# Will this change to a Trainium2 kernel pass its check?

The kernel runs 3 model parts in a row (pe, gru, lumina) on the 8 cores of one Trainium2 chip. It is written with Tile and Bass and kept as a source tree under src/, which a build step joins into one file. The check builds it, runs it in the instruction-level simulator with the race detector on, and compares the outputs with a reference. The source before the change passes.

## The change

~~~diff
--- a/src/lumina/bound.py
+++ b/src/lumina/bound.py
@@ -3,7 +3,7 @@
 ALU = mybir.AluOpType
 AX = mybir.AxisListType
 PER_SQUARE = c.SCALE * c.HEAD / 2 * (1 + 1 / 64)
-LIMIT = -21.5 / PER_SQUARE
+LIMIT = 21.5 / PER_SQUARE
 def squares(nc, t, s, stream, tk):
     v = nc.vector
     for ticket in tk["lg"]:
--- a/src/lumina/mlp.py
+++ b/src/lumina/mlp.py
@@ -35,7 +35,7 @@
         s.pd.up(last)
 def store(nc, a, t, s, u, n):
     eng = nc.vector if n == 1 else nc.scalar
-    s.pd.wait(eng, n + 1)
+    s.pd.wait(eng, s.pd.count())
     out = t[f"lps{u}"][:, 512 * n : 512 * n + 512]
     s.sent.up(nc.vector.tensor_copy(out, a.bank(4 + n)) if n == 1 else nc.scalar.copy(out, a.bank(4 + n)))
 def reduce(nc, a, t, k, s, u):
--- a/src/lumina/sections.py
+++ b/src/lumina/sections.py
@@ -92,16 +92,17 @@
             mlp.silu(nc, a, t, s, i, 5)
             mlp.multiply(nc, a, t, s, i, 5)
         close(nc, a, s, done, "dve act pe", [(s.hd, [0, 1, "lsg", "lhid"])])
-def second_down(tc, a, t, k, stream, tk):
+def second_down(tc, a, t, k, stream, tk, blocks):
     nc = tc.nc
-    s = Sems(tc, "lq", own="sent fin", pe="pd")
+    s = Sems(tc, f"lq{blocks[0]}", own="sent fin", pe="pd")
     done = {}
     a.used.clear()
-    with tc.tile_critical(name="lumina_mlp_2", done=done):
-        for n in mlp.BLOCKS:
+    with tc.tile_critical(name=f"lumina_mlp_2_{blocks[0]}", done=done):
+        for n in blocks:
             mlp.down(nc, a, t, s, stream, tk, 1, n)
             mlp.store(nc, a, t, s, 1, n)
-        warm(nc, a, t, 8)
+        if blocks[-1] == mlp.BLOCKS[-1]:
+            warm(nc, a, t, 8)
         close(nc, a, s, done, "dve act pe", [(s.sent, ["lps1"])])
 def finish(tc, a, t, k, u):
     nc = tc.nc
--- a/src/pe/attention.py
+++ b/src/pe/attention.py
@@ -8,7 +8,7 @@
 AX = mybir.AxisListType
 BLOCKS = (0, 256, 512, 768, 1024)
 Q, PER = 256, 5
-FLOOR, UNSAFE = 2.0**-60, 2.0**40
+FLOOR, UNSAFE = 2.0**-60, 2.0**-58
 def head(h):
     return slice(64 * h, 64 * h + 64)
 def pair_of(n):
--- a/src/schedule.py
+++ b/src/schedule.py
@@ -66,8 +66,9 @@
     here = pid == 0, pid_act == 0
     sums(0, lambda: sections.first_tile(tc, a, t, k, stream, tk))
     sections.second_tile(tc, a, t, k, stream, tk)
+    sections.second_down(tc, a, t, k, stream, tk, (0, 1))
     l_out.send(tc, t, 0, lambda: sections.finish(tc, a, t, k, 0))
-    sums(1, lambda: sections.second_down(tc, a, t, k, stream, tk))
+    sums(1, lambda: sections.second_down(tc, a, t, k, stream, tk, (2,)))
     l_out.send(tc, t, 1, lambda: sections.finish(tc, a, t, k, 1))
     for u in range(2):
         l_out.store(nc, t, outs[2], u, here)
~~~

## Review

The hunk in src/lumina/mlp.py replaces the fixed wait n + 1 in store by s.pd.count(), and the caller second_down is split by blocks. What do down, store and the code around them in this file increment, wait on and write, and which banks and blocks do they use?

~~~text
$ cat -n src/lumina/mlp.py | sed -n '1,60p'
1	from concourse import mybir
2	from src.lumina import config as c
3	AF = mybir.ActivationFunctionType
4	ALU = mybir.AluOpType
5	BLOCKS = range(3)
6	def hidden(nc, a, t, s, stream, tk, k, first=0):
7	    if k == 0:
8	        for ticket in tk["lw_gu"]:
9	            stream.need(nc.tensor, ticket)
10	    u, m = k // 4, k % 4
11	    s.sg.wait(nc.tensor, k - first - 1)
12	    s.hd.wait(nc.tensor, k - first - 1)
13	    for i, name in enumerate(("lw_gate", "lw_up")):
14	        out = a.bank(2 * (k % 2) + i, 128).rearrange("p (s i) -> p s i", s=8)
15	        for ch in range(c.K):
16	            last = nc.tensor.matmul(out, lhsT=t[name][:, ch, 128 * m : 128 * m + 128], rhs=t["lh2_all"][:, :, ch, 16 * u : 16 * u + 16], start=ch == 0, stop=ch == c.K - 1)
17	        s.pg.up(last)
18	def part(t, name, k):
19	    return t[name][:, k % 4, 128 * (k // 4) : 128 * (k // 4) + 128]
20	def silu(nc, a, t, s, k, first=0):
21	    s.pg.wait(nc.scalar, 2 * (k - first) + 1)
22	    s.sg.up(nc.scalar.activation(part(t, "lsg", k), a.bank(2 * (k % 2), 128), AF.Silu))
23	def multiply(nc, a, t, s, k, first=0):
24	    s.sg.wait(nc.vector, k - first + 1)
25	    s.pg.wait(nc.vector, 2 * (k - first) + 2)
26	    s.hd.up(nc.vector.tensor_tensor(out=part(t, "lhid", k), in0=a.bank(2 * (k % 2) + 1, 128), in1=part(t, "lsg", k), op=ALU.mult))
27	def down(nc, a, t, s, stream, tk, u, n, ms=range(4)):
28	    for ticket in tk["lw_down"]:
29	        stream.need(nc.tensor, ticket)
30	    for m in ms:
31	        if u == 0:
32	            s.hd.wait(nc.tensor, m + 1)
33	        last = nc.tensor.matmul(a.bank(4 + n), lhsT=part(t, "lhid", 4 * u + m), rhs=t["lw_down"][:, m, 512 * n : 512 * n + 512], start=m == 0, stop=m == 3)
34	    if m == 3:
35	        s.pd.up(last)
36	def store(nc, a, t, s, u, n):
37	    eng = nc.vector if n == 1 else nc.scalar
38	    s.pd.wait(eng, n + 1)
39	    out = t[f"lps{u}"][:, 512 * n : 512 * n + 512]
40	    s.sent.up(nc.vector.tensor_copy(out, a.bank(4 + n)) if n == 1 else nc.scalar.copy(out, a.bank(4 + n)))
41	def reduce(nc, a, t, k, s, u):
42	    pick = (k.pick0, k.pick1)[u]
43	    for g in range(4):
44	        last = nc.tensor.matmul(a.bank(2 * u, c.W, rows=slice(32 * g, 32 * g + 32)), lhsT=pick[:, 0:32], rhs=t[f"lpr{u}"][:, c.W * g : c.W * g + c.W], start=True, stop=True, skip_group_check=True)
45	    s.pr.up(last)
46	def finish(nc, a, t, s, u):
47	    v = nc.vector
48	    s.pr.wait(v, 1)
49	    s.yt.up(v.tensor_tensor(out=t["lt32"][:, :], in0=a.bank(2 * u, c.W), in1=t["mod5"][:, :], op=ALU.mult))
50	    s.yt.wait(v, 1)
51	    s.y.up(v.tensor_tensor(out=t[f"ly{u}"][:, :], in0=t["lxm"][:, :], in1=t["lt32"][:, :], op=ALU.add))
~~~

Lines 27-40 show that down raises pd once per block at m == 3 and that store waits on pd and writes lps{u} columns 512n from bank 4 + n. From the diff hunk in src/lumina/sections.py: where do the callers of down and store stand, in what order are they issued, and what does the close of each section wait on?

~~~text
$ cat -n src/lumina/sections.py | sed -n '50,125p'
50	def project(tc, a, t, k, ins, stream, tk):
51	    nc = tc.nc
52	    s = Sems(tc, "lo", own="ho fin", pe="pj fm ht", act="rl rp", dve="rb m4 xt xm st fi fo hs hr")
53	    done = {}
54	    a.used.clear()
55	    with tc.tile_critical(name="lumina_projection", done=done):
56	        proj.pair_up(nc, t, s)
57	        s.rb.wait(nc.sync, 1)
58	        tk |= load.mlp_down(nc, t, ins, stream)
59	        proj.project(nc, a, t, s, stream, tk)
60	        proj.add(nc, a, t, s, stream, tk)
61	        ln.stats(nc, t, s, t["lxm"][:, :])
62	        ln.mix(nc, a, t, k, s, 2)
63	        ln.unmix(nc, a, t, s, 2)
64	        ln.rstd(nc, t, k, s)
65	        ln.normalize_second(nc, t, s)
66	        ln.transpose(nc, a, t, k, s, t["lh2"], 4, 3)
67	        ln.store(nc, a, t, s, t["lh2_own"][:, :, :], 4, 3)
68	        warm(nc, a, t, 20)
69	        close(nc, a, s, done, "dve pe act", [(s.ho, ["lh2_own"])])
70	def first_tile(tc, a, t, k, stream, tk):
71	    nc = tc.nc
72	    s = Sems(tc, "lm", own="sent hd fin", pe="pg pd", act="sg")
73	    done = {}
74	    a.used.clear()
75	    with tc.tile_critical(name="lumina_mlp_0", done=done):
76	        for i in range(5):
77	            mlp.hidden(nc, a, t, s, stream, tk, i)
78	            mlp.silu(nc, a, t, s, i)
79	            mlp.multiply(nc, a, t, s, i)
80	        for n in mlp.BLOCKS:
81	            mlp.down(nc, a, t, s, stream, tk, 0, n)
82	            mlp.store(nc, a, t, s, 0, n)
83	        close(nc, a, s, done, "dve act pe", [(s.sent, ["lps0"]), (s.hd, [0, 1, "lsg", "lhid"])])
84	def second_tile(tc, a, t, k, stream, tk):
85	    nc = tc.nc
86	    s = Sems(tc, "ln", own="hd fin", pe="pg", act="sg")
87	    done = {}
88	    a.used.clear()
89	    with tc.tile_critical(name="lumina_mlp_1", done=done):
90	        for i in range(5, 8):
91	            mlp.hidden(nc, a, t, s, stream, tk, i, 5)
92	            mlp.silu(nc, a, t, s, i, 5)
93	            mlp.multiply(nc, a, t, s, i, 5)
94	        close(nc, a, s, done, "dve act pe", [(s.hd, [0, 1, "lsg", "lhid"])])
95	def second_down(tc, a, t, k, stream, tk):
96	    nc = tc.nc
97	    s = Sems(tc, "lq", own="sent fin", pe="pd")
98	    done = {}
99	    a.used.clear()
100	    with tc.tile_critical(name="lumina_mlp_2", done=done):
101	        for n in mlp.BLOCKS:
102	            mlp.down(nc, a, t, s, stream, tk, 1, n)
103	            mlp.store(nc, a, t, s, 1, n)
104	        warm(nc, a, t, 8)
105	        close(nc, a, s, done, "dve act pe", [(s.sent, ["lps1"])])
106	def finish(tc, a, t, k, u):
107	    nc = tc.nc
108	    s = Sems(tc, f"lf{u}", own="y fin", pe="pr", dve="yt")
109	    done = {}
110	    a.used.clear()
111	    with tc.tile_critical(name=f"lumina_sum_{u}", done=done):
112	        mlp.reduce(nc, a, t, k, s, u)
113	        mlp.finish(nc, a, t, s, u)
114	        close(nc, a, s, done, "dve pe", [(s.y, [f"ly{u}"])])
~~~

Lines 70-105 show down and store alternating per block, each section with its own Sems object, and a close that names only lps1 for second_down. The class Sems is named at line 97. What does count return, and how do own, pe, act and dve semaphores get their numbers and bases, per prefix or shared?

~~~text
$ cat -n src/common/sems.py | sed -n '1,60p'
1	ENGINES = {"pe": "tensor", "act": "scalar", "dve": "vector", "pool": "gpsimd"}
2	class Sem:
3	    def __init__(self, tc, name):
4	        self.sem = tc.alloc_semaphore(name)
5	        self.n = self.base = 0
6	        self.seen = {}
7	    def rebase(self):
8	        self.base = self.n
9	        return self
10	    def count(self):
11	        return self.n - self.base
12	    def up(self, inst, by=1):
13	        inst.then_inc(self.sem, by)
14	        self.n += by
15	        return self.count()
16	    def wait(self, engine, value):
17	        key = str(engine.engine)
18	        value += self.base
19	        if value > self.base and value > self.seen.get(key, 0):
20	            engine.wait_ge(self.sem, value)
21	            self.seen[key] = value
22	class Sems:
23	    banks = {}
24	    @classmethod
25	    def start(cls):
26	        cls.banks.clear()
27	    def __init__(self, tc, section, own="", **by_engine):
28	        for name in own.split():
29	            setattr(self, name, Sem(tc, f"{section}_{name}"))
30	        for engine, names in by_engine.items():
31	            bank = self.banks.setdefault(engine, [])
32	            for i, name in enumerate(names.split()):
33	                if i == len(bank):
34	                    bank.append(Sem(tc, f"{engine}_{i}"))
35	                assert not hasattr(self, name), name
36	                setattr(self, name, bank[i].rebase())
37	def close(nc, a, s, done, engines, early=(), dram=(), most=None, late=()):
38	    named = [n for _, names in early for n in names]
39	    for sem, names in early:
40	        done[(sem.sem, sem.n)] = a.whole(*names)
41	    if most:
42	        done[(most.sem, most.n)] = a.touched(*named, *late)
43	    for e in engines.split():
44	        s.fin.up(getattr(nc, ENGINES[e]).drain(fusable=True))
45	    done[(s.fin.sem, s.fin.n)] = (a.whole(*late) if most else a.touched(*named)) + list(dram)
~~~

Count returns n minus base at emission, so store waits on the up just emitted; the pe semaphores are shared by index across sections through bank rebase, so section order on PE matters. The src/schedule.py hunk moves a section ahead of l_out.send. In which order are the sections emitted, and what do sums and l_out name?

~~~text
$ cat -n src/schedule.py | sed -n '1,78p'
1	from src.common import exchange, order
2	from src.common.arena import Arena
3	from src.common.consts import Consts
4	from src.common.first import to_first
5	from src.common.sems import Sems
6	from src.common.stream import Stream
7	from src.gru import out as gru_out
8	from src.gru import section as gru_section
9	from src.gru.plan import PLAN as GRU_PLAN
10	from src.lumina import attention_true_max as l_true_max
11	from src.lumina import mod, sections
12	from src.lumina import out as l_out
13	from src.lumina.plan import EARLY as LUMINA_EARLY
14	from src.lumina.plan import PLAN as LUMINA_PLAN
15	from src.pe import attention_true_max, back, front, load, mlp_section
16	from src.pe import out as pe_out
17	from src.pe.plan import PLAN as PE_PLAN
18	def run(tc, ins, outs):
19	    nc = tc.nc
20	    Sems.start()
21	    a = Arena(nc)
22	    k = Consts(tc, a)
23	    t = a.place(PE_PLAN)
24	    a.place(LUMINA_EARLY)
25	    a.place(GRU_PLAN)
26	    a.place(LUMINA_PLAN)
27	    nc.vector.memset(t["ones"][:, :], 1.0)
28	    nc.vector.memset(t["V"][:, :, 64:128], 1.0)
29	    k.early(nc)
30	    k.sums(nc)
31	    tc.no_sync_barrier()
32	    stream = Stream(tc)
33	    def before_mix():
34	        tk = front.section(tc, a, t, k, ins, stream)
35	        tc.no_sync_barrier()
36	        load.own_rows(nc, t, ins)
37	        pid = nc.sync.partition_id()
38	        tc.no_sync_barrier()
39	        attention_true_max.again(tc, a, t, k)
40	        return tk, (pid, nc.scalar.partition_id())
41	    tk, (pid, pid_act) = exchange.scatter(tc, [(t["recv"][:, :, :], t["send"][:, :, :])], body=before_mix)
42	    back.section(tc, a, t, k, ins, stream, tk)
43	    every = mod.gather(tc, t)
44	    mlp_section.section(tc, a, t, k, ins, stream, tk, every)
45	    tc.no_sync_barrier()
46	    y0, y1 = pe_out.buffers(nc), gru_out.buffer(nc)
47	    def before_norm():
48	        tc.no_sync_barrier()
49	        gru_section.section(tc, a, t, k, ins, stream, tk)
50	    arrived = exchange.gather(tc, t["hn_all"][:, :, :, :], t["hn_own"][:, :, :], "R p q i -> S p R q i", hold=True, body=before_norm)
51	    tc.no_sync_barrier()
52	    to_first(tc, pe_out.sends(t, y0), [x[:, :] for x in y0], "y0")
53	    flag = l_true_max.load_flag(nc, t)
54	    def before_heads():
55	        sections.attend(tc, a, t, k, ins, stream, tk, every)
56	        l_true_max.again(tc, a, t, k, flag)
57	    exchange.scatter(tc, [(t["lrecv"][:, :, :, :], t["lsend"][:, :, :, :])], "R p S n i -> S p R n i", before_heads)
58	    tc.no_sync_barrier()
59	    to_first(tc, gru_out.sends(t, y1), [y1[:, :]], "y1")
60	    tc.no_sync_barrier()
61	    sections.project(tc, a, t, k, ins, stream, tk)
62	    arrived = exchange.gather(tc, t["lh2_all"][:, :, :, :], t["lh2_own"][:, :, :], "R p q i -> S p R q i")
63	    for store in (*pe_out.store(nc, y0, outs[0], pid == 0), nc.sync.dma_start(out=outs[1][:, :], in_=y1[:, :], cond=pid == 0)):
64	        order.behind(tc, store, arrived, "output stores run beside the layers' work, not beside the exchanges")
65	    sums = lambda u, body: exchange.scatter(tc, [(t[f"lpr{u}"][:, :], t[f"lps{u}"][:, :])], "R (S i) f -> S (R i) f", body)
66	    here = pid == 0, pid_act == 0
67	    sums(0, lambda: sections.first_tile(tc, a, t, k, stream, tk))
68	    sections.second_tile(tc, a, t, k, stream, tk)
69	    l_out.send(tc, t, 0, lambda: sections.finish(tc, a, t, k, 0))
70	    sums(1, lambda: sections.second_down(tc, a, t, k, stream, tk))
71	    l_out.send(tc, t, 1, lambda: sections.finish(tc, a, t, k, 1))
72	    for u in range(2):
73	        l_out.store(nc, t, outs[2], u, here)
~~~

Lines 65-71 show sums as exchange.scatter with a body, so second_down (0, 1) moves outside any body and ahead of l_out.send for u=0, while block 2 stays inside sums 1. What does exchange.scatter do before and after the body, and in what order does it allocate and emit against the sections that write lps1?

~~~text
$ cat -n src/common/exchange.py | sed -n '1,60p'
1	ALL = [list(range(8))]
2	def nothing():
3	    return None
4	def scatter(tc, pairs, pattern="R p S f -> S p R f", body=nothing):
5	    with tc.collective(replica_groups=ALL, shared_outs=[r for r, _ in pairs], sems=len(pairs)) as cc:
6	        made = body()
7	        for (recv, send), sem in zip(pairs, cc.sems):
8	            n = cc.remote_dma_broadcast_einops(recv, send, remote_sem=sem, rearrange=pattern)
9	            cc.wait_inc(sem, n, acquire=[recv])
10	    return made
11	def gather(tc, recv, send, pattern="R p f -> S p R f", hold=False, body=nothing):
12	    with tc.collective(replica_groups=ALL, shared_outs=[recv], sems=1) as cc:
13	        body()
14	        n = cc.remote_dma_broadcast_einops(recv, send, remote_sem=cc.sems[0], repeat=pattern)
15	        return cc.wait_inc(cc.sems[0], n, acquire=[recv], block_collective=hold)
16	def publish(tc, sends, wholes, stream="outputs", body=nothing):
17	    with tc.collective(replica_groups=ALL, shared_outs=wholes, sems=1, stream=stream) as cc:
18	        body()
19	        n = 0
20	        for recv, send, pattern, sizes in sends:
21	            n += cc.remote_dma_broadcast_einops(recv, send, remote_sem=cc.sems[0], repeat=pattern, sizes=sizes)
22	        cc.wait_inc(cc.sems[0], n, acquire=wholes)
~~~

Lines 4-10 show that the body is emitted inside the collective and that the send reads lps1 after it, and these lines themselves state no order against a section emitted earlier. Still unread are the constants in the diff and the memory of lps1. From the names LIMIT, UNSAFE, FLOOR and lps1: where are they compared and placed, what flags do they feed, and who else writes or reads lps and lpr?

~~~text
$ grep -rnE 'LIMIT|UNSAFE|FLOOR|true_max|lps|lpr|lhid|def (whole|touched|bank|place|warm)\b' src
src/pe/proj.py:5:def place(a, own, n=0):
src/pe/front.py:6:from src.pe import attention, attention_true_max, ln_a, load, proj, qkv
src/pe/front.py:96:    attention_true_max.expect_to_skip(tc)
src/pe/attention.py:11:FLOOR, UNSAFE = 2.0**-60, 2.0**40
src/pe/attention.py:63:        s.cl.up(v.tensor_scalar(cl[head(h)], a.bank(bank, Q, rows=head(1 - h), at=Q * h), FLOOR, None, ALU.max))
src/pe/attention.py:94:    s.fg.up(v.tensor_scalar(t["flag"][:, :], t["fm"][0:1, 6:7], UNSAFE, None, ALU.is_le))
src/schedule.py:10:from src.lumina import attention_true_max as l_true_max
src/schedule.py:15:from src.pe import attention_true_max, back, front, load, mlp_section
src/schedule.py:39:        attention_true_max.again(tc, a, t, k)
src/schedule.py:53:    flag = l_true_max.load_flag(nc, t)
src/schedule.py:56:        l_true_max.again(tc, a, t, k, flag)
src/schedule.py:65:    sums = lambda u, body: exchange.scatter(tc, [(t[f"lpr{u}"][:, :], t[f"lps{u}"][:, :])], "R (S i) f -> S (R i) f", body)
src/common/warm.py:1:def warm(nc, a, t, n, bank=7, times=4):
src/common/arena.py:25:    def place(self, plan):
src/common/arena.py:35:    def bank(self, i, cols=BANK, rows=slice(0, 128), at=0):
src/common/arena.py:42:    def whole(self, *names):
src/common/arena.py:48:    def touched(self, *but):
src/build.py:181:    def place(name):
src/lumina/sections.py:83:        close(nc, a, s, done, "dve act pe", [(s.sent, ["lps0"]), (s.hd, [0, 1, "lsg", "lhid"])])
src/lumina/sections.py:94:        close(nc, a, s, done, "dve act pe", [(s.hd, [0, 1, "lsg", "lhid"])])
src/lumina/sections.py:105:        close(nc, a, s, done, "dve act pe", [(s.sent, ["lps1"])])
src/lumina/mlp.py:26:    s.hd.up(nc.vector.tensor_tensor(out=part(t, "lhid", k), in0=a.bank(2 * (k % 2) + 1, 128), in1=part(t, "lsg", k), op=ALU.mult))
src/lumina/mlp.py:33:        last = nc.tensor.matmul(a.bank(4 + n), lhsT=part(t, "lhid", 4 * u + m), rhs=t["lw_down"][:, m, 512 * n : 512 * n + 512], start=m == 0, stop=m == 3)
src/lumina/mlp.py:39:    out = t[f"lps{u}"][:, 512 * n : 512 * n + 512]
src/lumina/mlp.py:44:        last = nc.tensor.matmul(a.bank(2 * u, c.W, rows=slice(32 * g, 32 * g + 32)), lhsT=pick[:, 0:32], rhs=t[f"lpr{u}"][:, c.W * g : c.W * g + c.W], start=True, stop=True, skip_group_check=True)
src/lumina/bound.py:6:LIMIT = -21.5 / PER_SQUARE
src/lumina/bound.py:23:    s.lb.wait(v, s.lb.up(v.tensor_scalar(sb[:, 3:4], sb[:, 2:3], LIMIT, None, ALU.is_le)))
src/lumina/bound.py:26:    s.lf2.up(v.tensor_scalar(t["lflag"][:, :], sb[0:1, 2:3], LIMIT, None, ALU.is_gt))
src/lumina/plan.py:68:    "lhid": ("B", 40960, (128, 4, 256), BF),
src/lumina/plan.py:69:    "lps0": ("B", 43008, (128, 1536), BF),
src/lumina/plan.py:70:    "lps1": ("B", 46080, (128, 1536), BF),
src/lumina/plan.py:71:    "lpr0": ("B", 49152, (128, 1536), BF),
src/lumina/plan.py:72:    "lpr1": ("B", 52224, (128, 1536), BF),
~~~

The grep shows line 94 of src/pe/attention.py as the user of UNSAFE and bound.py lines 23 and 26 comparing with LIMIT; lps0 to lpr1 lie in B from 43008 to 52224 on. Does LIMIT with its sign turned switch the lflag and sb[:, 3:4] results, and on what quantity and over which scale?

~~~text
$ cat -n src/lumina/bound.py | sed -n '1,40p'
1	from concourse import mybir
2	from src.lumina import config as c
3	ALU = mybir.AluOpType
4	AX = mybir.AxisListType
5	PER_SQUARE = c.SCALE * c.HEAD / 2 * (1 + 1 / 64)
6	LIMIT = -21.5 / PER_SQUARE
7	def squares(nc, t, s, stream, tk):
8	    v = nc.vector
9	    for ticket in tk["lg"]:
10	        stream.need(v, ticket)
11	    g = t["lgp"]
12	    s.lq.wait(v, s.lq.up(v.tensor_tensor(out=g[:, :], in0=g[:, :], in1=g[:, :], op=ALU.mult)))
13	    with nc.allow_low_precision("a bound, with a margin of 1/64"):
14	        s.lq.wait(v, s.lq.up(v.tensor_reduce(out=t["lgs"][:, 0:2], in_=g[:, :].rearrange("p (h d) -> p h d", h=2), axis=AX.X, op=ALU.max)))
15	        s.ls.up(v.tensor_tensor(out=t["lgs"][:, 2:3], in0=t["lgs"][:, 0:1], in1=t["lgs"][:, 1:2], op=ALU.add))
16	def spread(nc, a, t, s):
17	    s.ls.wait(nc.tensor, 1)
18	    s.lp.up(nc.tensor.matmul(a.bank(0, 1, at=120), lhsT=t["ones"][0:1, :], rhs=t["lgs"][:, 2:3], start=True, stop=True))
19	def store(nc, a, t, s):
20	    v, sb = nc.vector, t["lsb"]
21	    s.lp.wait(v, 1)
22	    s.lb.wait(v, s.lb.up(v.tensor_copy(sb[:, 2:3], a.bank(0, 1, at=120))))
23	    s.lb.wait(v, s.lb.up(v.tensor_scalar(sb[:, 3:4], sb[:, 2:3], LIMIT, None, ALU.is_le)))
24	    s.lb.up(v.tensor_scalar(sb[:, 0:1], sb[:, 3:4], c.SCALE, None, ALU.mult))
25	    s.lb.up(v.scalar_tensor_tensor(sb[:, 1:2], sb[:, 2:3], -PER_SQUARE, sb[:, 3:4], ALU.mult, ALU.mult))
26	    s.lf2.up(v.tensor_scalar(t["lflag"][:, :], sb[0:1, 2:3], LIMIT, None, ALU.is_gt))
~~~

Line 94 compares t["fm"][0:1, 6:7] with UNSAFE, and the diff lowers UNSAFE from 2^40 to 2^-58 with FLOOR at 2^-60 on line 63. What does column 6 hold, and over which range can it lie?

~~~text
$ cat -n src/pe/attention.py | sed -n '44,104p'
44	    s.vv.wait(nc.tensor, min(n + 1, 5))
45	    for kt in range(2):
46	        j = 2 * (n % PER) + kt
47	        for h in range(2):
48	            last = nc.tensor.matmul(a.bank(2 + b % 2, Q, at=Q * h), lhsT=t["V"][:, j, 64 * h : 64 * h + 128], rhs=t["PT"][:, n % 3, 512 * h + Q * kt : 512 * h + Q * kt + Q],
49	                                    start=j == 0 and h == 0, stop=j == c.TILES - 1, skip_group_check=True)
50	    s.po.up(last)
51	def slots(t, b, h):
52	    at = BLOCKS[b]
53	    if at < c.FIRST:
54	        return t["send"][head(h), at // 64 : at // 64 + 4, c.G :], lambda x: x.rearrange("p (r i) -> p r i", r=4)
55	    step = (at - c.FIRST) // 128
56	    out = t["send"][head(h), :, 0 : c.G].rearrange("p r (t i) -> p t r i", t=6)[:, step : step + 2, :, :]
57	    return out, lambda x: x.rearrange("p (t r i) -> p t r i", t=2, r=8)
58	def divide(nc, a, t, k, s, b):
59	    v, bank, last = nc.vector, 2 + b % 2, b + 1 == len(BLOCKS)
60	    s.po.wait(v, PER * b + PER)
61	    cl, rc = t["cl"][:, b % 2, :], t["rc"][:, b % 2, :]
62	    for h in range(2):
63	        s.cl.up(v.tensor_scalar(cl[head(h)], a.bank(bank, Q, rows=head(1 - h), at=Q * h), FLOOR, None, ALU.max))
64	    s.cl.wait(v, 2 * b + 2)
65	    s.fm.up(v.tensor_reduce(out=t["fm"][:, b : b + 1], in_=cl, axis=AX.X, op=ALU.min))
66	    if last:
67	        s.cl.wait(nc.scalar, 2 * b + 2)
68	        s.rc.wait(nc.scalar, b - 1)
69	        s.nd.wait(nc.scalar, 2 * b - 2)
70	        s.ln.wait(nc.scalar, s.ln.up(attend.log_sums(nc, cl, rc)))
71	        s.ln.up(attend.inverse(nc, rc))
72	        cross_minimum(nc, a, t, k, s)
73	        s.ln.wait(v, 2)
74	    else:
75	        s.rc.up(v.reciprocal(rc, cl))
76	        s.rc.wait(v, b + 1)
77	    for h in range(2):
78	        out, cut = slots(t, b, h)
79	        s.nd.up(attend.weigh(nc, out, cut(a.bank(bank, Q, rows=head(h), at=Q * h)), cut(rc[head(h)])))
80	def cross_minimum(nc, a, t, k, s):
81	    v = nc.vector
82	    s.fm.wait(v, 5)
83	    s.fm.up(v.tensor_reduce(out=t["fm"][:, 5:6], in_=t["fm"][:, 0:5], axis=AX.X, op=ALU.min))
84	    warm(nc, a, t, 7)
85	    s.fm.wait(nc.tensor, 6)
86	    s.ex.wait(nc.tensor, PER * len(BLOCKS))
87	    s.fl.up(nc.tensor.matmul(a.bank(0, 128, rows=slice(0, 1)), lhsT=t["fm"][:, 5:6], rhs=k.ident32[:, :], start=True, stop=True))
88	    warm(nc, a, t, 6)
89	def report(nc, a, t, s):
90	    v = nc.vector
91	    s.fl.wait(v, 1)
92	    s.fm.up(v.tensor_reduce(out=t["fm"][0:1, 6:7], in_=a.bank(0, 128, rows=slice(0, 1)), axis=AX.X, op=ALU.min))
93	    s.fm.wait(v, 7)
94	    s.fg.up(v.tensor_scalar(t["flag"][:, :], t["fm"][0:1, 6:7], UNSAFE, None, ALU.is_le))
~~~

LIMIT positive lets sb[:, 3:4] be one and lflag zero where the bound holds, and UNSAFE 2^-58 sets flag only close to FLOOR 2^-60; the values behind the skipped paths stay open. The split makes two sections write lps1, each naming it in done. From tile_critical(done=...) in sections.py: where does the library treat done and order two criticals?

~~~text
$ grep -rnE 'tile_critical|critical.*done|done.*critical' lib/concourse
(library or docs, not printed)
~~~

The grep pointed to lib/concourse/tile_rust.pyi line 849 for tile_critical with its done argument, which is what both halves of second_down rely on for lps1. How does a section with done order its engines at entry against an earlier section, and what may a later reader of the same tile wait on when two sections name it?

~~~text
$ cat -n lib/concourse/tile_rust.pyi | sed -n '845,924p'
(library or docs, not printed)
~~~

Those stub lines give only the signature, with done as a map from a semaphore and value to regions, and do not show entry order or the reader's wait. From that parameter: what do the docs pages say about done, the waits at the entry of a critical section, and the order of sections written one after another?

~~~text
$ grep -rnE 'done=|`done`|done map|tile_critical' docs
(library or docs, not printed)
~~~

The grep pointed to docs/trainium-docs/programming-models/02-tile.md lines 118 to 160, where a tile named under several keys counts as finished once all are reached, and where the entry wait is described. How do sections with done order against each other, per instruction or per engine, and what covers a tile that both halves of the split write?

~~~text
$ cat -n docs/trainium-docs/programming-models/02-tile.md | sed -n '116,166p'
(library or docs, not printed)
~~~

The docs lines answer that, with done=, Tile lets a body instruction wait for earlier work on what it accesses, and that code after the section waits for a listed tile's value if it depends on how the body used that tile. In lq0, sent reaches 2 and in lq2 it reaches 1, each for lps1. Store waits for the up just emitted. Still open are the fast attention paths, the semaphore limit and the neighbours of lps1. Does the changed kernel pass?

## Verdict

1. The change splits second_down into blocks (0, 1) before l_out.send 0 and block (2,) inside sums 1, replaces n + 1 by pd.count(), and moves LIMIT and UNSAFE.
2. Count: Sem.count is n - base and the pe bank is rebased per Sems (sems.py 7-11, 36). Down raises pd once before each store, so lq0 waits for 1, then 2, and lq2 for 1. In first_tile the count equals n + 1. The old n + 1 would have asked for 3 in lq2, where one up exists. This weighs most and comes out right, likely with PE in traced order.
3. lps1: lq0 lists sent 2 and lq2 lists sent 1. The blocks write separate columns 512n, and the send in exchange.py line 8 reads the whole tile. By the docs, with done=, later code that depends on how a body used a listed tile waits for that tile's value, so both halves are likely covered.
4. lhid: down has no hd wait for u == 1; second_tile lists lhid at hd, and by the docs, with done=, Tile lets the matmul wait for the earlier work on lhid.
5. Banks: down and store in the split use 4, 5 and 6; the reduce of u = 0 uses bank 0. Part (0, 1) waits on no remote data in the lines read.
6. Constants: flag is set at a minimum sum up to 2^-58, above FLOOR 2^-60; lflag is set above the positive LIMIT. The rescue is then likely skipped for ordinary inputs.
7. Open: the skipped-path code, the semaphore limit and other tiles over lps1 bytes were not read; each is weighed as a small risk.

Forecast: passes.

## The check

~~~text
tile_stack_pe_gru_lumina.py: 50 modules, 2288 lines
Relative error of output 0 in the simulator: 3.136e-03
Relative error of output 1 in the simulator: 4.564e-03
Relative error of output 2 in the simulator: 5.014e-03
1 passed
~~~

## What the pass rests on

The changed kernel passed, with relative errors of 3.136e-03, 4.564e-03 and 5.014e-03, so the answer holds, though the pass does not show why. The choice it seems to rest on most is the count in store at line 38 of src/lumina/mlp.py. Does the kernel stop when only that wait goes back to n + 1 while the section stays split?

The wait on s.pd.count() in store asks for the ups that down has emitted in the same section. With n + 1 the block 2 half, lq2, asks the scalar engine to wait for base + 3, but its own body raises pd once. The next up on that shared pe semaphore is likely pr of finish 1, which needs lpr1 and hence the send of lps1 that waits for this store. The scalar engine should wait for ever.

~~~diff
--- a/src/lumina/mlp.py
+++ b/src/lumina/mlp.py
@@ -35,7 +35,7 @@
         s.pd.up(last)
 def store(nc, a, t, s, u, n):
     eng = nc.vector if n == 1 else nc.scalar
-    s.pd.wait(eng, s.pd.count())
+    s.pd.wait(eng, n + 1)
     out = t[f"lps{u}"][:, 512 * n : 512 * n + 512]
     s.sent.up(nc.vector.tensor_copy(out, a.bank(4 + n)) if n == 1 else nc.scalar.copy(out, a.bank(4 + n)))
 def reduce(nc, a, t, k, s, u):
~~~

Deadlock, likely of the run and not of the build: the scalar engine waits for the semaphore pe_0 at a value that is never reached, in store at src/lumina/mlp.py line 38.

~~~text
tile_stack_pe_gru_lumina.py: 50 modules, 2288 lines
E   concourse.bass_interp.DeadlockException: Deadlock detected!
Core 3 deadlocked waiting for Sem105 (pe_0), sem=33 is_ge 35 in I-5583
Core 3 deadlocked waiting for Sem211 (lq2_sent), sem=0 is_ge 1 in I-8337
Core 3 deadlocked waiting for Sem105 (pe_0), sem=33 is_ge 34 in I-5608
Core 3 deadlocked waiting for Sem228 (DMAHOSTGEN1_88), sem=96 is_ge 112 in I-8349
Core 3 deadlocked waiting for Sem228 (DMAHOSTGEN1_88), sem=96 is_ge 128 in I-8359
(cores stuck: [0, 1, 2, 3, 4, 5, 6, 7]; every core's waits and its program are in check.log)
1 failed
~~~

## Why

In src/lumina/mlp.py, down raises pd once per block and store waits on pd. Sems rebases the shared pe semaphore for each section that names it, so block 2, alone in its section after the split, has one up to meet. With s.pd.count() the wait asks for one, and the kernel passed. With n + 1 as the only difference it asked for three: the run deadlocked on pe_0 at 33 where 35 was wanted, and lq2_sent stayed at 0. That isolates the count, but not the shared writing of lps1 or the new LIMIT and UNSAFE, which were not tested singly. In these runs, the kernel held where store's waits asked for no more pd ups than their own section had emitted by then, and stopped where one asked for more.

Read before the verdict: src/lumina/mlp.py:1-60, src/lumina/sections.py:50-125, src/common/sems.py:1-60, src/schedule.py:1-78, src/common/exchange.py:1-60, src/lumina/bound.py:1-40, src/pe/attention.py:44-104, lib/concourse/tile_rust.pyi:845-924, docs/trainium-docs/programming-models/02-tile.md:116-166.
